# Will this change to a Trainium2 kernel pass its check?

The kernel runs 3 model parts in a row (ditl, santa, persimmon) on the 8 cores of one Trainium2 chip. It is written with Tile and Bass and kept as a source tree under src/, which a build step joins into one file. The check builds it, runs it in the instruction-level simulator with the race detector on, and compares the outputs with a reference. The source before the change passes.

## The change

~~~diff
--- a/src/common/norm.py
+++ b/src/common/norm.py
@@ -1,4 +1,4 @@
-from src.common.types import ADD, MUL, POW, SUB
+from src.common.types import ADD, BF16, MUL, POW, SUB
 def stats(nc, s, x, work, i):
     return s.dve.up(nc.vector.bn_stats(out=work[:, 6 * i : 6 * i + 6], in_=x))
 def normalise(nc, s, out, x, work, groups, eps, minus_half, rows=slice(0, 128)):
@@ -15,11 +15,13 @@
             for i, part in enumerate(x)]
 def chunks(x):
     return [x[:, i : i + 512] for i in range(0, x.shape[1], 512)]
+def places(env, first, n):
+    return [(env.arena.bank(first + 2 * (k // 8) + (k % 8 > 4)).bitcast(BF16)[:, at * 128 : (at + 1) * 128]) for k in range(n) for at in ((k % 8) % 5,)]
 def turn(nc, s, banks, cols, ident, ready):
     for k, (dst, src) in enumerate(zip(banks, cols)):
         if k % 4 == 0:
             nc.tensor.wait_ge(s.dve.sem, ready[k // 4])
         last = nc.tensor.transpose(dst, src, ident)
-        if (k + 1) % 4 == 0:
+        if k % 8 in (4, 7):
             yield s.pe.up(last)
 
--- a/src/ditl/layer.py
+++ b/src/ditl/layer.py
@@ -62,10 +62,10 @@
         attention.run(env, m)
         for g, mix in enumerate((m.mix0, m.mix1)):
             exchange.scatter(cc, 5, m.mixes[:, :, g, :], mix[:], "R p (S i) -> S p R i", wait=g == 1, acquire=m.mixes[:])
-        warm.up(env, 6, 7)
+        warm.up(env, 4, 7)
         mod.columns(env, m, 1, 1)
         mod.gate(env, m, 0, 0)
-        warm.up(env, 4, 7)
+        warm.up(env, 8, 7)
 def feed_forward_half(env, load_next):
     m = env.ditl
     out.run(env, m)
--- a/src/ditl/ln.py
+++ b/src/ditl/ln.py
@@ -1,17 +1,17 @@
 from src.common import norm
 from src.common.section import section
-from src.common.types import ACT, ADD, BF16, MUL
+from src.common.types import ACT, ADD, MUL
 from src.ditl import config as cfg
 def turned(env, m, s, x):
     nc, c = env.nc, env.consts
     ready = norm.normalise(nc, s, m.xn[:], norm.chunks(x), m.work, 2, cfg.EPS, c.minus_half)
-    banks = [env.arena.bank(2 + k // 4).bitcast(BF16)[:, (k % 4) * 128 : (k % 4 + 1) * 128] for k in range(8)]
+    banks = norm.places(env, 2, 8)
     return banks, list(norm.turn(nc, s, banks, [m.xn[:, k * 128 : (k + 1) * 128] for k in range(8)], c.ident[:], ready))
 def modulated(env, m, s, out, banks, first):
     nc = env.nc
     for k in range(8):
         shift, scale = (m.cols[:, i + k : i + k + 1] for i in (first, first + 8))
-        if k < 4:
+        if k < 5:
             s.dve.up(nc.vector.tensor_scalar(out=out[:, k, :], in0=banks[k], scalar1=scale, scalar2=shift, op0=MUL, op1=ADD))
         else:
             s.act.up(nc.scalar.activation(out[:, k, :], banks[k], ACT.Identity, bias=shift, scale=scale))
--- a/src/persimmon/keys.py
+++ b/src/persimmon/keys.py
@@ -1,20 +1,23 @@
 from src.common.groups import Groups
 from src.common.section import section
 from src.common.types import BF16
-def turn(env, m, j, banks=(0, 1, 2, 3)):
-    nc, a, c, kr = env.nc, env.arena, env.consts, env.stream.get(f"c_k{j}")
-    with section(env, f"c_keys{j}", j % 2) as s:
+def turn(env, m, banks=(0, 1, 2, 3)):
+    nc, a, c = env.nc, env.arena, env.consts
+    with section(env, "c_keys") as s:
         groups = Groups(env, s, banks)
-        for n in range(4):
+        for n in range(12):
+            kr = env.stream.get(f"c_k{n // 4}")
+            pair = kr[:, 2 * (n % 4) : 2 * (n % 4) + 2, :]
             def matmuls(bank):
                 for i in range(8):
-                    src = kr[:, 2 * n + i // 4, (i % 4) * 128 : (i % 4 + 1) * 128]
-                    last = nc.tensor.transpose(bank.bitcast(BF16)[:, i * 128 : (i + 1) * 128], src, c.ident[:])
+                    last = nc.tensor.transpose(bank.bitcast(BF16)[:, i * 128 : (i + 1) * 128], pair[:, i // 4, (i % 4) * 128 : (i % 4 + 1) * 128], c.ident[:])
                 return last
-            eng, up, copy = ((nc.vector, s.dve, nc.vector.tensor_copy), (nc.scalar, s.act, nc.scalar.copy))[n % 2]
-            out = kr[:, 2 * n : 2 * n + 2, :].rearrange("p g f -> p (g f)")
-            groups.run(matmuls, (eng, up, lambda bank: [copy(out, bank.bitcast(BF16))]))
-        s.free(s.pe, kr, c.ident, *a.banks(*banks))
-        s.free(s.dve, kr, *a.banks(*banks))
-        s.free(s.act, kr, *a.banks(*banks))
+            eng, up, copy = ((nc.vector, s.dve, nc.vector.tensor_copy), (nc.scalar, s.act, nc.scalar.copy))[n % 2 and n < 11]
+            groups.run(matmuls, (eng, up, lambda bank: [copy(pair.rearrange("p g f -> p (g f)"), bank.bitcast(BF16))]))
+            if n % 4 == 3:
+                for up in (s.pe, s.dve, s.act):
+                    s.free(up, kr)
+        s.free(s.pe, c.ident, *a.banks(*banks))
+        s.free(s.dve, *a.banks(*banks))
+        s.free(s.act, *a.banks(*banks))
 
--- a/src/persimmon/layer.py
+++ b/src/persimmon/layer.py
@@ -5,8 +5,8 @@
     m = env.persimmon = env.arena.table("c", plan.TABLE)
     prepare.load(env, m)
     prepare.coefficients(env, m)
-def turn_keys(env, part):
-    keys.turn(env, env.persimmon, part)
+def turn_keys(env):
+    keys.turn(env, env.persimmon)
 def load_projection(env, i):
     weights.projection(env, i)
 def load_values(env, js):
--- a/src/santa/layer.py
+++ b/src/santa/layer.py
@@ -38,17 +38,15 @@
         attention.run(env, m)
         for g, mix in ((1, m.mix1), (0, m.mix0)):
             exchange.scatter(cc, 3, m.mixes[:, :, :, 64 * g : 64 * g + 48], mix[:], "R p h (S i) -> S p R h i", wait=g == 0, acquire=m.mixes[:])
-    warm.up(env, 20, 3)
+    warm.up(env, 32, 3)
     at = {name: env.pack_b.at[name][0] for name in env.pack_b.at}
     with tc.collective(replica_groups=ALL, shared_outs=[env.y0_all[:, :, :], m.h2s1[:]], sems=2) as cc:
         ditl.finish(env, cc, 1)
         out.run(env, m, x, (at["g_m"], at["b_m"]))
         exchange.gather(cc, 0, m.h2s1[:], m.h2[:, 1], "R p k i -> S p R k i")
     env.b_up = at["b_up"]
-    out.add_bias(env, m)
-    for j in range(3):
-        persimmon.turn_keys(env, j)
-    warm.up(env, 14, 7)
+    persimmon.turn_keys(env)
+    warm.up(env, 4, 7)
 def down(env, cc, slot, g, nb):
     m = env.santa
     part = ffn.down(env, m, g, nb)
@@ -70,6 +68,8 @@
         for part in range(4):
             ffn.up(env, m, 1, part, env.b_up, hold_pool=part == 0)
             stream.pause()
+            if part == 1:
+                out.add_bias(env, m)
             if part == 0:
                 exchange.gather(cc, 6, m.h2s0[:], m.h2[:, 0], "R p k i -> S p R k i")
         ditl.store(env, (0,))
--- a/src/santa/ln.py
+++ b/src/santa/ln.py
@@ -10,12 +10,12 @@
         for i in range(2):
             norm.stats(nc, s, x[:, i * 512 : (i + 1) * 512], m.work, i)
         ready = norm.normalise(nc, s, m.xn[:], norm.chunks(x), m.work, 2, cfg.EPS, c.minus_half)[-1]
-        banks = [a.bank(k // 4).bitcast(BF16)[:, (k % 4) * 128 : (k % 4 + 1) * 128] for k in range(8)]
+        banks = norm.places(env, 0, 8)
         one, two = norm.turn(nc, s, banks, [m.xn[:, k:1024:8] for k in range(8)], c.ident[:], [ready] * 2)
-        for eng, up, n, lo, copy in ((nc.vector, s.dve, one, 0, nc.vector.tensor_copy), (nc.scalar, s.act, two, 4, nc.scalar.copy)):
+        for i, (eng, up, n, lo, hi, copy) in enumerate(((nc.vector, s.dve, one, 0, 5, nc.vector.tensor_copy), (nc.scalar, s.act, two, 5, 8, nc.scalar.copy))):
             eng.wait_ge(s.pe.sem, n)
-            src = halves(a.bank(lo // 4).bitcast(BF16)[:, 0:512].rearrange("p (k t) -> p k t", k=4))
-            up.up(copy(m.xt[:, :, lo : lo + 4, :], src))
+            src = halves(a.bank(i).bitcast(BF16)[:, 0 : (hi - lo) * 128].rearrange("p (k t) -> p k t", k=hi - lo))
+            up.up(copy(m.xt[:, :, lo:hi, :], src))
         nc.scalar.preload_act_table(ACT.Exp)
         s.free(s.dve, x, m.xn, m.work, m.xt, c.minus_half, *a.banks(0))
         s.free(s.act, m.xt, *a.banks(0))
@@ -24,11 +24,11 @@
 def second(env, m, s, cols):
     nc, c, a = env.nc, env.consts, env.arena
     ready = norm.normalise(nc, s, m.xn2[:], norm.chunks(m.x1), m.work, 4, cfg.EPS, c.minus_half)
-    banks = [a.bank(k // 4).bitcast(BF16)[:, (k % 4) * 128 : (k % 4 + 1) * 128] for k in range(16)]
+    banks = norm.places(env, 0, 16)
     for b, n in enumerate(norm.turn(nc, s, banks, [m.xn2[:, k * 128 : (k + 1) * 128] for k in range(16)], c.ident[:], ready)):
         eng = (nc.vector, nc.scalar)[b % 2]
         eng.wait_ge(s.pe.sem, n)
-        for k in range(4 * b, 4 * b + 4):
+        for k in range(8 * (b // 2) + 5 * (b % 2), 8 * (b // 2) + (5, 8)[b % 2]):
             gain, bias = (m.cols[:, i + k : i + k + 1] for i in cols)
             out, src = m.h2[:, :, k, :], banks[k].rearrange("p (g i) -> p g i", g=2)[:, :, 0:48]
             if b % 2 == 0:
--- a/src/santa/out.py
+++ b/src/santa/out.py
@@ -32,9 +32,12 @@
     with section(env, "b_bd", 0) as s:
         for nb in range(4):
             part = slice(nb * 512, (nb + 1) * 512)
-            last = bias.start(nc, a.bank(4 + nb), c.ones, m.brow, 2 + nb // 2, slice(nb % 2 * 512, (nb % 2 + 1) * 512), stop=True)
+            bank = a.bank(6 + nb % 2)
+            if nb > 1:
+                nc.tensor.wait_ge(s.dve.sem, nb - 1)
+            last = bias.start(nc, bank, c.ones, m.brow, 2 + nb // 2, slice(nb % 2 * 512, (nb % 2 + 1) * 512), stop=True)
             nc.vector.wait_ge(s.pe.sem, s.pe.up(last))
-            s.dve.up(nc.vector.tensor_tensor(out=m.x1[:, part], in0=a.bank(4 + nb), in1=m.x1[:, part], op=ADD))
-        s.free(s.pe, m.brow, c.ones, *a.banks(4, 5, 6, 7))
-        s.free(s.dve, m.x1, *a.banks(4, 5, 6, 7))
+            s.dve.up(nc.vector.tensor_tensor(out=m.x1[:, part], in0=bank, in1=m.x1[:, part], op=ADD))
+        s.free(s.pe, m.brow, c.ones, *a.banks(6, 7))
+        s.free(s.dve, m.x1, *a.banks(6, 7))
 
~~~

## Review

The diff moves out.add_bias in src/santa/layer.py from before the key turns to inside the feed-forward loop, after part 1. What stands around both places and between them?

~~~text
$ cat -n src/santa/layer.py | sed -n '1,80p'
1	from src.common import exchange, warm
2	from src.common.types import ALL
3	from src.ditl import layer as ditl
4	from src.persimmon import layer as persimmon
5	from src.persimmon import weights as persimmon_weights
6	from src.santa import attention, ffn, fold, ln, out, plan, qkv, weights
7	def load(env):
8	    env.santa = env.arena.table("b", plan.TABLE)
9	    env.pack_b = fold.load(env, env.santa)
10	    env.nc.vector.memset(env.santa.mixes[:], 0.0)
11	def early(env):
12	    nc, m = env.nc, env.santa
13	    env.pack_b.turn(nc, env.arena.bank(3), env.consts.ident)
14	    fold.bias(env, m)
15	    weights.out(env, range(4))
16	def attention_half(env):
17	    tc, m, x = env.tc, env.santa, env.ditl.y
18	    warm.up(env, 6, 7)
19	    ln.first(env, m, x)
20	    env.pack_b.out(env.nc, m.cols[:], "b_q", "b_m")
21	    fold.bias_out(env, m)
22	    with tc.collective(replica_groups=ALL, shared_outs=[m.xs0[:], m.xs1[:], m.kvs[:], m.mixes[:]], sems=4) as cc:
23	        exchange.gather(cc, 0, m.xs1[:], m.xt[:, 1], "R p k i -> S p R k i")
24	        qkv.keys_values(env, m)
25	        exchange.gather(cc, 2, m.kvs[:], m.kv[:], "R p k t -> S p R k t")
26	        exchange.gather(cc, 1, m.xs0[:], m.xt[:, 0], "R p k i -> S p R k i")
27	        env.stream.hold()
28	        weights.out(env, range(4, 8))
29	        weights.up(env, (0, 1))
30	        out.load(env, m)
31	        persimmon.load(env)
32	        env.stream.hold()
33	        weights.up(env, (2, 3))
34	        persimmon_weights.keys(env)
35	        warm.up(env, 12, 3)
36	        qkv.queries(env, m)
37	        qkv.order(env, m)
38	        attention.run(env, m)
39	        for g, mix in ((1, m.mix1), (0, m.mix0)):
40	            exchange.scatter(cc, 3, m.mixes[:, :, :, 64 * g : 64 * g + 48], mix[:], "R p h (S i) -> S p R h i", wait=g == 0, acquire=m.mixes[:])
41	    warm.up(env, 20, 3)
42	    at = {name: env.pack_b.at[name][0] for name in env.pack_b.at}
43	    with tc.collective(replica_groups=ALL, shared_outs=[env.y0_all[:, :, :], m.h2s1[:]], sems=2) as cc:
44	        ditl.finish(env, cc, 1)
45	        out.run(env, m, x, (at["g_m"], at["b_m"]))
46	        exchange.gather(cc, 0, m.h2s1[:], m.h2[:, 1], "R p k i -> S p R k i")
47	    env.b_up = at["b_up"]
48	    out.add_bias(env, m)
49	    for j in range(3):
50	        persimmon.turn_keys(env, j)
51	    warm.up(env, 14, 7)
52	def down(env, cc, slot, g, nb):
53	    m = env.santa
54	    part = ffn.down(env, m, g, nb)
55	    exchange.scatter(cc, slot, getattr(m, f"z{nb}")[:], part[:], "R (S i) t f -> S (R i) t f", i=16)
56	def add_up(env, cc, slot, g, nb, which):
57	    m, dst = env.santa, env.y1[g][nb]
58	    y = ffn.add_up(env, m, g, nb, which, env.persimmon.work if g else None)
59	    exchange.to_core_0(env, cc, slot, [dst[r] for r in range(8)], y, dst)
60	def store(env, g, nb):
61	    cols = slice(nb * 512, (nb + 1) * 512)
62	    with exchange.on_core_0(env):
63	        env.nc.sync.dma_start(out=env.outs[1][384 * g : 384 * g + 384, cols].rearrange("(r i) f -> r i f", i=48), in_=env.y1[g][nb])
64	def block_1(env):
65	    tc, m, stream = env.tc, env.santa, env.stream
66	    stream.hold()
67	    weights.down(env)
68	    landing = [m.h2s0[:], m.z0[:], m.z1[:], m.z2[:], m.z3[:], env.y1[1][0:2]]
69	    with tc.collective(replica_groups=ALL, shared_outs=landing, sems=7) as cc:
70	        for part in range(4):
71	            ffn.up(env, m, 1, part, env.b_up, hold_pool=part == 0)
72	            stream.pause()
73	            if part == 0:
74	                exchange.gather(cc, 6, m.h2s0[:], m.h2[:, 0], "R p k i -> S p R k i")
75	        ditl.store(env, (0,))
76	        for nb in range(4):
77	            down(env, cc, nb, 1, nb)
78	            stream.pause()
79	            if nb == 0:
80	                ditl.store(env, (2,))
~~~

The lines show add_bias leaving the spot before turn_keys for the open collective of block_1, among ffn.up parts and after weights.down is queued. The diff has add_bias use m.brow and m.x1. Following env.arena.table("b", plan.TABLE): where do m.brow and m.x1 lie, and who shares those bytes?

~~~text
$ cat -n src/santa/plan.py | sed -n '1,70p'
1	from src.common.types import BF16, F32, KB
2	A = 4 * KB
3	T = A + 196 * KB
4	TABLE = {
5	    "wf": ([128, 8, 512], BF16, A + 44 * KB),
6	    "ga": ([128, 2, 2, 8], BF16, A + 58 * KB + 512),
7	    "ga32": ([128, 2, 2, 8], F32, A + 58 * KB + 576),
8	    "fold": ([128, 2, 256], F32, A + 59 * KB),
9	    "rows": ([44, 128], BF16, A + 96 * KB),
10	    "cols": ([128, 44], F32, T + 6688),
11	    "bias": ([128, 4], F32, T + 6880),
12	    "work": ([128, 64], F32, A + 8 * KB),
13	    "brow": ([128, 1024], BF16, A + 67 * KB),
14	    "xn": ([128, 1024], BF16, A + 6 * KB),
15	    "xt": ([128, 2, 8, 48], BF16, A + 40 * KB),
16	    "xs0": ([128, 8, 8, 48], BF16, A + 12 * KB),
17	    "xs1": ([128, 8, 8, 48], BF16, A + 18 * KB),
18	    "kv": ([128, 2, 96], BF16, A + 42 * KB),
19	    "kvs": ([128, 8, 2, 96], BF16, A + 24 * KB),
20	    "q": ([128, 2, 768], BF16, A + 28 * KB),
21	    "kt": ([128, 768], BF16, A + 31 * KB),
22	    "vt": ([128, 768], BF16, A + 32 * KB + 512),
23	    "v": ([128, 6, 128], BF16, A + 34 * KB),
24	    "mixes": ([128, 8, 2, 128], BF16, A + 36 * KB),
25	    "p": ([128, 3, 768], BF16, A + 44 * KB),
26	    "pt": ([128, 2, 768], BF16, A + 49 * KB),
27	    "mixq": ([128, 2, 128], BF16, A + 52 * KB),
28	    "nm": ([128, 12], F32, A + 52 * KB + 512),
29	    "sums": ([128, 12], F32, A + 52 * KB + 576),
30	    "rec": ([128, 12], F32, A + 52 * KB + 640),
31	    "mix0": ([128, 2, 384], BF16, A + 64 * KB),
32	    "mix1": ([128, 2, 384], BF16, A + 65 * KB + 512),
33	    "x1": ([128, 2048], F32, A + 12 * KB),
34	    "xn2": ([128, 2048], BF16, A + 20 * KB),
35	    "h2": ([128, 2, 16, 48], BF16, A + 24 * KB),
36	    "h2s1": ([128, 8, 16, 48], BF16, A + 40 * KB),
37	    "h2s0": ([128, 8, 16, 48], BF16, A + 52 * KB),
38	    "hid0": ([128, 8, 384], BF16, A + 28 * KB),
39	    "hid1": ([128, 8, 384], BF16, A + 34 * KB),
40	    "part0": ([128, 3, 512], BF16, A + 20 * KB),
41	    "part1": ([128, 3, 512], BF16, A + 23 * KB),
42	    "part2": ([128, 3, 512], BF16, A),
43	    **{f"z{i}": ([128, 3, 512], BF16, A + (64 + 3 * i) * KB) for i in range(4)},
44	    **{f"y{i}": ([128, 512], BF16, A + (4 + i) * KB) for i in range(4)},
45	}
~~~

Two placements matter: brow is at A+67 KB for 2 KB, while z1 starts at A + (64 + 3) KB, the same address, and z1 is in landing, shared by the collective opened at src/santa/layer.py line 69, before the moved add_bias. What does src/santa/out.py load into brow, and what does add_bias read from it?

~~~text
$ cat -n src/santa/out.py | sed -n '1,45p'
1	from src.common import bias, norm
2	from src.common.section import section
3	from src.common.types import ADD
4	from src.santa import ln
5	def load(env, m):
6	    halves = [env.ins[name][h : h + 1024] for name in ("santa_b_o", "santa_b_down") for h in (0, 1024)]
7	    bias.load(env.nc.sync, m.brow, halves)
8	def run(env, m, x, cols):
9	    nc, a, c = env.nc, env.arena, env.consts
10	    ws = [env.stream.get(f"b_o{j}") for j in range(8)]
11	    with section(env, "b_out", 1) as s:
12	        for nb in range(4):
13	            bank, part, half = a.bank(4 + nb), slice(nb * 512, (nb + 1) * 512), slice(nb % 2 * 512, (nb % 2 + 1) * 512)
14	            bias.start(nc, bank, c.ones, m.brow, nb // 2, half)
15	            for k in range(16):
16	                last = nc.tensor.matmul(bank, m.mixes[:, k // 2, k % 2, :], ws[k // 2][:, k % 2, part], start=False, stop=k == 15)
17	                if nb + k == 0:
18	                    env.stream.go(nc.tensor)
19	            nc.vector.wait_ge(s.pe.sem, s.pe.up(last))
20	            n = s.dve.up(nc.vector.tensor_tensor(out=m.x1[:, part], in0=bank, in1=x[:, half], op=ADD))
21	            nc.vector.wait_ge(s.dve.sem, n)
22	            norm.stats(nc, s, m.x1[:, part], m.work, nb)
23	        s.free(s.pe, *ws, m.mixes, m.brow, c.ones, *a.banks(4, 5, 6, 7))
24	        s.free(s.dve, x, *a.banks(4, 5, 6, 7))
25	        ln.second(env, m, s, cols)
26	        s.free(s.pe, m.xn2, c.ident, *a.banks(0, 2))
27	        s.free(s.dve, m.x1, m.xn2, m.work, m.cols, m.h2, *a.banks(0, 2))
28	        s.free(s.act, m.h2, m.cols, *a.banks(0, 2))
29	        s.free(s.pool, m.work, c.minus_half)
30	def add_bias(env, m):
31	    nc, a, c = env.nc, env.arena, env.consts
32	    with section(env, "b_bd", 0) as s:
33	        for nb in range(4):
34	            part = slice(nb * 512, (nb + 1) * 512)
35	            last = bias.start(nc, a.bank(4 + nb), c.ones, m.brow, 2 + nb // 2, slice(nb % 2 * 512, (nb % 2 + 1) * 512), stop=True)
36	            nc.vector.wait_ge(s.pe.sem, s.pe.up(last))
37	            s.dve.up(nc.vector.tensor_tensor(out=m.x1[:, part], in0=a.bank(4 + nb), in1=m.x1[:, part], op=ADD))
38	        s.free(s.pe, m.brow, c.ones, *a.banks(4, 5, 6, 7))
39	        s.free(s.dve, m.x1, *a.banks(4, 5, 6, 7))
~~~

out.run accumulates brow rows 0 and 1; add_bias reads rows 2 and 3 on PE, so brow must stay intact until the moved add_bias. Where are arena tables, banks, sections, frees and the waits of shared landings defined, and which lines of src/ touch brow or the z tiles?

~~~text
$ grep -rnE 'class Arena|def table|def banks?\b|def section|def free|def hold|def pause|def scatter|def gather|def start|brow|acquire|shared_outs|landing|f"z\{|z[0-3]\b|add_bias|tile_release|release_|def places|def up' src
src/ditl/layer.py:5:def start(env):
src/ditl/layer.py:24:    landing = [m.z0[:], m.z1[:], m.q[0:64, 0], m.q[64:128, 1], m.k[0:64, 0], m.k[64:128, 1], m.v[:, :, :, 0:64], m.mixes[:]]
src/ditl/layer.py:25:    with tc.collective(replica_groups=ALL, shared_outs=landing, sems=6) as cc:
src/ditl/layer.py:31:        exchange.gather(cc, 0, m.z0[:], m.part0[:], "R i f -> S R (i f)")
src/ditl/layer.py:50:                    exchange.scatter(cc, 1, dst[rows, h], own[rows].rearrange("p s (g i) -> p s g i", g=2), "R p S g i -> S p g R i", wait=last, acquire=dst[:])
src/ditl/layer.py:52:                    exchange.scatter(cc, 2, dst[rows, h], own[rows], "R p S t -> S p R t", wait=last, acquire=dst[:])
src/ditl/layer.py:54:        exchange.scatter(cc, 3, m.v[:, :, :, 0:64], m.vo[:].rearrange("p s (h f) -> p s h f", h=2), "R p S h f -> S p R h f", acquire=m.v[:])
src/ditl/layer.py:56:        exchange.gather(cc, 4, m.z1[:], m.part1[:], "R i f -> S R (i f)")
src/ditl/layer.py:64:            exchange.scatter(cc, 5, m.mixes[:, :, g, :], mix[:], "R p (S i) -> S p R i", wait=g == 1, acquire=m.mixes[:])
src/ditl/plan.py:25:    "brow": ([128, 1024], BF16, A + 76 * KB),
src/ditl/plan.py:39:    "z0": ([8, 2048], BF16, A + 84 * KB),
src/ditl/plan.py:40:    "z1": ([8, 4096], BF16, A + 88 * KB),
src/ditl/mod.py:31:    nc, c, n, z = env.nc, env.consts, TILES[part], (m.z0, m.z1)[part]
src/ditl/mod.py:51:            nc.tensor.matmul(bank, c.ones[0:8, :], m.z1[:, cols], start=True, stop=False)
src/ditl/mod.py:55:        s.free(s.pe, m.z1, m.bgate, c.ones, *a.banks(4, 5))
src/ditl/weights.py:16:def up(env, js):
src/ditl/ffn.py:6:def up(env, m):
src/ditl/ffn.py:30:            bias.start(nc, a.bank(nb), c.ones, m.brow, 2, slice(nb * 512, (nb + 1) * 512))
src/ditl/ffn.py:40:        s.free(s.pe, m.hid, m.brow, c.ones, *a.banks(0, 1))
src/ditl/qkv.py:5:    bias.load(env.nc.gpsimd, m.brow, [env.ins[name][:] for name in ("ditl_b_v", "ditl_b_o", "ditl_b_down")])
src/ditl/qkv.py:41:            bias.start(nc, ps, c.ones, m.brow, 0, cols)
src/ditl/qkv.py:47:        s.free(s.pe, m.h, m.brow, c.ones, *ws, *a.banks(6, 7))
src/ditl/out.py:19:            bias.start(nc, a.bank(nb), c.ones, m.brow, 1, cols)
src/ditl/out.py:27:        s.free(s.pe, *ws, m.mixes, m.brow, c.ones, *a.banks(0))
src/common/warm.py:2:def up(env, n, bank, which=0):
src/common/bias.py:4:def start(nc, bank, ones, rows, i, cols, stop=False):
src/common/section.py:6:    def up(self, inst, by=1):
src/common/section.py:15:    def free(self, count, *tensors, at=None):
src/common/section.py:18:def section(env, name, which=0):
src/common/arena.py:4:class Arena:
src/common/arena.py:18:    def table(self, layer, rows):
src/common/arena.py:23:    def bank(self, i, n=1):
src/common/arena.py:25:    def banks(self, *which):
src/common/stream.py:12:    def hold(self):
src/common/stream.py:14:    def pause(self):
src/common/exchange.py:7:def _land(cc, slot, inc, wait, acquire, sources=()):
src/common/exchange.py:11:        cc.wait_inc(cc.sems[slot], Due.total.pop(key), acquire=[acquire], acquire_for_writing=list(sources))
src/common/exchange.py:12:def gather(cc, slot, dst, src, pattern, wait=True, acquire=None):
src/common/exchange.py:14:    _land(cc, slot, inc, wait, dst if acquire is None else acquire)
src/common/exchange.py:15:def scatter(cc, slot, dst, src, pattern, wait=True, acquire=None, **sizes):
(63 lines in all)
~~~

The grep listed 40 of 63 lines, so it is not complete for brow; it located Arena in src/common/arena.py, section in src/common/section.py and landing waits in src/common/exchange.py. Following Arena.table and banks: are overlapping names one allocation or separately tracked tiles, and does banks(0) cover banks 0 and 1?

~~~text
$ cat -n src/common/arena.py | sed -n '1,45p'
1	from src.common.types import F32, KB, P
2	SLAB = 207 * KB
3	BANK = 512
4	class Arena:
5	    def __init__(self, nc, stack):
6	        self.nc = nc
7	        self.base = -(-nc.sbuf_base // 32) * 32
8	        self.slab = stack.enter_context(nc.sbuf_tensor("slab", [P, SLAB // 4], F32))
9	        assert nc.sbuf_base == self.base + SLAB
10	        pairs = [nc.alloc_psum_tensor(f"pair{i}", [P, 2, BANK], F32) for i in range(2)]
11	        self.psum = [pairs[0], pairs[0], pairs[1], pairs[1], *(nc.alloc_psum_tensor(f"bank{i}", [P, 1, BANK], F32) for i in range(4, 8))]
12	    def place(self, name, shape, dtype, at):
13	        size = 4 if dtype == F32 else 2
14	        for d in shape[1:]:
15	            size *= d
16	        assert at % 32 == 0 and at + size <= SLAB, (name, at, size)
17	        return self.nc.alloc_sbuf_tensor_at(name, list(shape), dtype, offset=self.base + at)
18	    def table(self, layer, rows):
19	        out = Table()
20	        for name, (shape, dtype, at) in rows.items():
21	            setattr(out, name, self.place(f"{layer}_{name}", shape, dtype, at))
22	        return out
23	    def bank(self, i, n=1):
24	        return self.psum[i][:, :, :] if n == 2 else self.psum[i][:, i % 2 if i < 4 else 0, :]
25	    def banks(self, *which):
26	        return list({id(self.psum[i]): self.psum[i] for i in which}.values())
27	class Table:
28	    pass
~~~

The 40 printed lines left the library's rule for shared_outs open: landing includes z1 and the collective is entered before the moved add_bias. In lib/concourse, where is collective defined, and which lines name shared_outs?

~~~text
$ grep -rnE 'shared_outs|def collective' lib/concourse
(library or docs, not printed)
~~~

Arena shows every table row placed at a fixed offset as its own tensor, so b_brow and b_z1 overlap, and banks(0) covers the pair 0 and 1. The library grep pointed to lib/concourse/tile.py line 2266 for the definition of collective. What does entry take of the shared_outs tensors, and does it order or refuse a later read of an overlapping one?

~~~text
$ cat -n lib/concourse/tile.py | sed -n '2266,2345p'
(library or docs, not printed)
~~~

Entry takes the shared_outs tensors through _collective_alloc and starts the barrier there, so z1 is taken before add_bias runs; those lines did not show what a later read of an overlapping tensor does. What do the docs state about tensors at overlapping offsets, release and reuse?

~~~text
$ grep -rnE 'overlap|alloc_sbuf_tensor_at|another tensor|same bytes|stale|shared_outs' docs
(library or docs, not printed)
~~~

The docs grep pointed to docs/trainium-docs/programming-models/02-tile.md lines 48, 62, 87 and 154, of which line 154, on critical sections with done=, counts alloc_sbuf_tensor_at tensors on shared bytes under different names as aliases, and line 87 wants a tile that other cores write to be listed by the signal that allows it, through release= or shared_outs (for remote_sem_update, synchronizes= too). Hazard one: brow read after z1 is handed over. Hazard two: banks 6 and 7. What do the docs state about a read after the handover?

~~~text
$ cat -n docs/trainium-docs/programming-models/02-tile.md | sed -n '80,159p'
(library or docs, not printed)
~~~

The docs want the signal that allows other cores' writes into a tile to list that tile, and for sections with done= they say that Tile orders accesses to such aliases outside a critical body and at its edges; a peer's z1 send is permitted by the entry barrier. Following down and add_up in src/santa/layer.py: does any wait on peers after add_bias stand before the z1 scatter?

~~~text
$ cat -n src/santa/layer.py | sed -n '64,110p'
64	def block_1(env):
65	    tc, m, stream = env.tc, env.santa, env.stream
66	    stream.hold()
67	    weights.down(env)
68	    landing = [m.h2s0[:], m.z0[:], m.z1[:], m.z2[:], m.z3[:], env.y1[1][0:2]]
69	    with tc.collective(replica_groups=ALL, shared_outs=landing, sems=7) as cc:
70	        for part in range(4):
71	            ffn.up(env, m, 1, part, env.b_up, hold_pool=part == 0)
72	            stream.pause()
73	            if part == 0:
74	                exchange.gather(cc, 6, m.h2s0[:], m.h2[:, 0], "R p k i -> S p R k i")
75	        ditl.store(env, (0,))
76	        for nb in range(4):
77	            down(env, cc, nb, 1, nb)
78	            stream.pause()
79	            if nb == 0:
80	                ditl.store(env, (2,))
81	            else:
82	                persimmon.load_projection(env, nb - 1)
83	            if nb > 1:
84	                add_up(env, cc, 2 + nb, 1, nb - 2, nb % 2)
85	def block_0(env):
86	    tc, m, c, stream = env.tc, env.santa, env.persimmon, env.stream
87	    with tc.collective(replica_groups=ALL, shared_outs=[c.hs[:], c.xr[:], env.y1[1][2:4], m.z0[:], m.z1[:]], sems=6) as cc:
88	        ffn.up(env, m, 0, 0, env.b_up)
89	        stream.pause()
90	        ditl.store(env, (1, 3))
91	        add_up(env, cc, 1, 1, 2, 1)
92	        add_up(env, cc, 2, 1, 3, 0)
93	        ffn.up(env, m, 0, 1, env.b_up)
94	        stream.pause()
95	        persimmon.load_values(env, (0,))
96	        persimmon.norm(env)
97	        persimmon.share(env, cc, 0, 5)
98	        ffn.up(env, m, 0, 2, env.b_up)
99	        stream.pause()
100	        ffn.up(env, m, 0, 3, env.b_up)
101	        stream.pause()
102	        persimmon.project(env)
103	        persimmon.load_values(env, (1, 2))
104	        persimmon.rotate(env)
105	        down(env, cc, 3, 0, 0)
106	        stream.pause()
107	        persimmon.load_output(env)
108	        store(env, 1, 0)
109	        down(env, cc, 4, 0, 1)
110	        stream.pause()
~~~

Lines 76 to 84 put z1's scatter at nb 1 and the first add_up at nb 2, so add_up orders nothing before z1's scatter; a wait for every peer's z0 before the z1 send could still cover brow. Following exchange.scatter, called by down: does it wait for z0 arrivals there, and on which engine?

~~~text
$ cat -n src/common/exchange.py | sed -n '1,50p'
1	from contextlib import contextmanager
2	from concourse import mybir
3	from concourse.replica_groups import get_cc_xor_peer_info
4	from src.common.types import CORES
5	class Due:
6	    total = {}
7	def _land(cc, slot, inc, wait, acquire, sources=()):
8	    key = (id(cc), slot)
9	    Due.total[key] = Due.total.get(key, 0) + inc
10	    if wait:
11	        cc.wait_inc(cc.sems[slot], Due.total.pop(key), acquire=[acquire], acquire_for_writing=list(sources))
12	def gather(cc, slot, dst, src, pattern, wait=True, acquire=None):
13	    inc = cc.remote_dma_broadcast_einops(dst, src, remote_sem=cc.sems[slot], repeat=pattern)
14	    _land(cc, slot, inc, wait, dst if acquire is None else acquire)
15	def scatter(cc, slot, dst, src, pattern, wait=True, acquire=None, **sizes):
16	    inc = cc.remote_dma_broadcast_einops(dst, src, remote_sem=cc.sems[slot], rearrange=pattern, sizes=sizes or None)
17	    _land(cc, slot, inc, wait, dst if acquire is None else acquire)
18	def to_core_0(env, cc, slot, dst, src, whole):
19	    for arm in env.tc.SwitchCoreId([mybir.EngineType.Pool], n=128):
20	        rank = arm.logical % CORES
21	        peers = [get_cc_xor_peer_info(arm.logical - rank + r, r, node_id_4=arm.node_id_4) for r in range(CORES)]
22	        to = peers[rank]
23	        cc.remote_dma(dst[rank], src, remote_sem=cc.sems[slot], pid=to.peer_pid, routing_id=to.peer_routing_id, dma_engine_mask=to.peer_dma_mask)
24	        if rank == 0:
25	            cc.wait_inc(cc.sems[slot], sum(p.peer_dma_mask.bit_count() for p in peers), acquire=[whole])
26	def from_core_7(env, cc, slot, dst, src):
27	    for arm in env.tc.SwitchCoreId([mybir.EngineType.Pool], n=128):
28	        rank = arm.logical % CORES
29	        peers = [get_cc_xor_peer_info(arm.logical - rank + 7, 7 ^ r, node_id_4=arm.node_id_4) for r in range(CORES)]
30	        for r, to in enumerate(peers if rank == 7 else ()):
31	            cc.remote_dma(dst, src(r), remote_sem=cc.sems[slot], pid=to.peer_pid, routing_id=to.peer_routing_id, dma_engine_mask=to.peer_dma_mask)
32	        cc.wait_inc(cc.sems[slot], peers[rank].peer_dma_mask.bit_count(), acquire=[dst])
33	@contextmanager
34	def on_core_0(env):
35	    with env.tc.If(env.pid == 0):
36	        yield
~~~

Exchange shows scatter sending and then calling cc.wait_inc for z0 before down sends z1; its engine was not shown. The earlier grep pointed to lib/concourse/tile.py lines 671 and 692, the collective's class. Does its text order wait_inc before later sends?

~~~text
$ cat -n lib/concourse/tile.py | sed -n '656,735p'
(library or docs, not printed)
~~~

A comment in the class text (line 716) ties its field for the last wait that Pool executes to block_collective=True, and exchange.py line 11 passes no such argument, so z0's wait likely runs off Pool and holds back no z1 send. What class of result does the check give? Bodies of section, Groups, stream, bias.load and ffn stay unread.

## Verdict

1. The change moves add_bias from before block_1 into its collective, after ffn.up part 1. It also regroups PSUM transposes and merges the key sections.
2. plan.py line 13 puts brow at A+67 KB for 2 KB; line 43 puts z1 at A+67 KB for 3 KB. Tile sees aliases (arena.py lines 17 to 21), but a peer's write is allowed by the entry barrier that lists z1 (santa/layer.py lines 68 and 69).
3. Before, PE read brow rows 2 and 3 ahead of that entry, so the barrier covered the read. Now the read follows it.
4. Heaviest risk: a peer's z1 scatter (layer.py lines 55 and 77, nb 1) against this core's brow read. add_up starts at nb 2 (lines 83 and 84), too late. The z0 wait (exchange.py line 11) lacks block_collective=True, so Pool likely does not hold z1's send for it. The h2s0 gather is traced before add_bias. No line read orders the peer's write after the read: it should fire as a race, likely with correct bytes in simulated time.
5. Banks 6 and 7: the bank of step nb-2 is reused after DVE count nb-1, which closes reuse inside add_bias. Use by ffn.up is open, weighed low.
6. Transposes: five times 128 bf16 columns fit a bank, and banks(0) covers its pair (arena.py lines 10, 11 and 26). Closed for placement.
7. Merged keys: free, Groups and stream.get were not read. Open, weighed below the race.

Forecast: data race.

## The check

~~~text
tile_stack_ditl_santa_persimmon.py: 50 modules, 1743 lines
E   concourse.bass_interp.WorkerRaceCondition: Worker process crashed during simulation: 1 (exit code 1), 2 (exit code 1), 3 (exit code 1), 4 (exit code 1), 6 (exit code 1), 7 (exit code 1), 8 (exit code 1)
E   Worker 1 raised bass_rust.RaceCondition: Multi-core race on timed_kernel/b_z1_1302: prior op issued by core 0, current op issued by core 4 (detected on core 0)
E   WRITE(timed_kernel/b_z1_1302) without proper synchronization with prior op READ(timed_kernel/b_brow_1271) which is core 0 PE instruction #1397, but this WRITE is only synchronized with core 0 PE instructions through #1232.
E   Prior Instruction I-3117 :  PE Matmult wait:S[DMAHOSTGEN3_88]>=80 out=[dt.float32@bank6_set:[[512, 128], [1, 512]]] in=[dt.bfloat16@timed_kernel/b_brow_1271_set+65536:[[1024, 1], [1, 512]], dt.bfloat16@timed_kernel/const_ones_169_set+8192:[[128, 1], [1, 128]]] start_tensor_calc=True stop_tensor_calc=True tile_size=(32, 128) tile_position=(64, 0)  update:S[pe0]++1 layer=timed_kernel
E   Current Instruction I-3320 :  PL RemoteDMABroadcastHostgenTriggerAnt wait:S[DMAHOSTGEN0_88]>=96 out=[dt.bfloat16@timed_kernel/b_z1_1302_set:[[1536, 128], [1, 1536]]] in=[dt.bfloat16@timed_kernel/b_part1_1299_set:[[1536, 128], [1, 1536]]] contiguous_bytes=3072 remote_sem=133 remote_sem_name=collective_5_88 local_sem_update=SyncUpdate(sync_type='semaphore', id=155, ant_name='DMAHOSTGEN2_88', update_mode='sem-add-imm', update_value=16, update_reg=None) src_stride_d=4194304 src_stride_i=262144 src_stride_j=0 dst_stride_s=4194304 dst_stride_i=262144 dst_stride_j=0 dim_i=16 dim_j=1 dst_shared=False cce=0 cce_dtype=0 replica_group_size=8 port_peer_only=False  layer=timed_kernel
E   Prior READ AP: PhysicalAccessPattern(ap=[[1024, 1], [1, 512]], offset=65536, dtype=dt.bfloat16, dynamic_ap_info=None, memref='timed_kernel/b_brow_1271', memsetref='timed_kernel/b_brow_1271_set', shape_register=None, bass_ap=None)
E   Current WRITE AP: PhysicalAccessPattern(ap=[[1536, 16], [1, 1536]], offset=98304, dtype=dt.bfloat16, dynamic_ap_info=None, memref='timed_kernel/b_z1_1302', memsetref='timed_kernel/b_z1_1302_set', shape_register=None, bass_ap=None)
E   Shadow view of prior READ:1793
E   Shadow view of current WRITE:1856
E   Prior Instruction Traceback:
E     File "test_sim_stack_ditl_santa_persimmon.py", line 1161, in test_tile_stack_ditl_santa_persimmon
E       _rtest()
E     File "test_sim_stack_ditl_santa_persimmon.py", line 867, in test_tile_stack_ditl_santa_persimmon
E       _ret = tile_stack_ditl_santa_persimmon_kernel(tc, ins, outs)
E     File "src/main.py:23, in tile_stack_ditl_santa_persimmon_kernel
E       schedule__run(env)
E     File "src/schedule.py:9, in schedule__run
E       santa_layer__block_1(env)
E     File "src/santa/layer.py:72, in santa_layer__block_1
E       santa_out__add_bias(env, m)
E     File "src/santa/out.py:38, in santa_out__add_bias
E       last = common_bias__start(nc, bank, c.ones, m.brow, 2 + nb // 2, slice(nb % 2 * 512, (nb % 2 + 1) * 512), stop=True)
E     File "src/common/bias.py:6, in common_bias__start
E       return nc.tensor.matmul(bank, ones[p, 0 : bank.shape[0]], rows[p, cols], start=True, stop=stop)
E   Current Instruction Traceback:
E     File "test_sim_stack_ditl_santa_persimmon.py", line 1161, in test_tile_stack_ditl_santa_persimmon
E       _rtest()
E     File "test_sim_stack_ditl_santa_persimmon.py", line 867, in test_tile_stack_ditl_santa_persimmon
E       _ret = tile_stack_ditl_santa_persimmon_kernel(tc, ins, outs)
E     File "src/main.py:23, in tile_stack_ditl_santa_persimmon_kernel
E       schedule__run(env)
E     File "src/schedule.py:9, in schedule__run
E       santa_layer__block_1(env)
E     File "src/santa/layer.py:77, in santa_layer__block_1
E       santa_layer__down(env, cc, nb, 1, nb)
E     File "src/santa/layer.py:53, in santa_layer__down
E       common_exchange__scatter(cc, slot, getattr(m, f"z{nb}")[:], part[:], "R (S i) t f -> S (R i) t f", i=16)
E     File "src/common/exchange.py:16, in common_exchange__scatter
E       inc = cc.remote_dma_broadcast_einops(dst, src, remote_sem=cc.sems[slot], rearrange=pattern, sizes=sizes or None)
E     File "concourse/tile.py", line 989, in remote_dma_broadcast_einops
E     File "concourse/bass.py", line 830, in remote_dma_broadcast_einops
E   (The other workers' errors are in this exception's `raised`, and on stderr.)
1 failed
~~~

## Finding the cause

The message answers the class: a race between core 0's PE read of b_brow at partition 64 and core 4's Pool send into b_z1. A place for brow is needed that stays intact from out.load to add_bias and lies outside block_1's landing. Which offsets do the plans and the stream place across src/?

~~~text
$ grep -rnE KB src
src/ditl/plan.py:1:from src.common.types import BF16, F32, KB
src/ditl/plan.py:2:A = 4 * KB
src/ditl/plan.py:5:    "x1": ([128, 1024], F32, A + 2 * KB),
src/ditl/plan.py:6:    "xn": ([128, 1024], BF16, A + 6 * KB),
src/ditl/plan.py:7:    "work": ([128, 64], F32, A + 8 * KB),
src/ditl/plan.py:8:    "own": ([128, 32], F32, A + 8 * KB + 256),
src/ditl/plan.py:9:    "cond": ([1, 128], BF16, A + 40 * KB),
src/ditl/plan.py:10:    "th": ([1, 128], F32, A + 41 * KB),
src/ditl/plan.py:11:    "srow": ([1, 128], BF16, A + 42 * KB),
src/ditl/plan.py:12:    "sc": ([128, 1], BF16, A + 8 * KB + 448),
src/ditl/plan.py:13:    "cols": ([128, 48], F32, A + 8 * KB + 480),
src/ditl/plan.py:14:    "bmod": ([128, 96], F32, A + 8 * KB + 672),
src/ditl/plan.py:15:    "rows": ([96, 128], BF16, A + 9 * KB + 32),
src/ditl/plan.py:16:    "part0": ([16, 128], BF16, A + 9 * KB + 288),
src/ditl/plan.py:17:    "part1": ([32, 128], BF16, A + 9 * KB + 544),
src/ditl/plan.py:18:    "y": ([128, 1024], BF16, A + 10 * KB),
src/ditl/plan.py:19:    "pt": ([128, 2, 8, 512], BF16, A + 12 * KB),
src/ditl/plan.py:20:    "hid": ([128, 32, 128], BF16, A + 28 * KB),
src/ditl/plan.py:21:    "h": ([128, 8, 128], BF16, A + 28 * KB),
src/ditl/plan.py:22:    "qo": ([128, 8, 128], BF16, A + 30 * KB),
src/ditl/plan.py:23:    "ko": ([128, 8, 128], BF16, A + 32 * KB),
src/ditl/plan.py:24:    "vo": ([128, 8, 128], BF16, A + 34 * KB),
src/ditl/plan.py:25:    "brow": ([128, 1024], BF16, A + 76 * KB),
src/ditl/plan.py:26:    "q": ([128, 2, 2, 8, 64], BF16, A + 44 * KB),
src/ditl/plan.py:27:    "k": ([128, 2, 8, 128], BF16, A + 48 * KB),
src/ditl/plan.py:28:    "v": ([128, 8, 2, 65], BF16, A + 52 * KB),
src/ditl/plan.py:29:    "mw": ([128, 4, 128], BF16, A + 54 * KB + 256),
src/ditl/plan.py:30:    "mixq": ([128, 8, 128], BF16, A + 55 * KB + 256),
src/ditl/plan.py:31:    "rec": ([128, 4, 4], F32, A + 57 * KB + 256),
src/ditl/plan.py:32:    "mix0": ([128, 512], BF16, A + 58 * KB),
src/ditl/plan.py:33:    "mix1": ([128, 512], BF16, A + 59 * KB),
src/ditl/plan.py:34:    "mixes": ([128, 8, 2, 64], BF16, A + 60 * KB),
src/ditl/plan.py:35:    "h2": ([128, 8, 128], BF16, A + 62 * KB),
src/ditl/plan.py:36:    "gate0": ([128, 1024], F32, A + 68 * KB),
src/ditl/plan.py:37:    "gate1": ([128, 1024], F32, A + 72 * KB),
src/ditl/plan.py:38:    "tmp": ([128, 1024], F32, A + 80 * KB),
src/ditl/plan.py:39:    "z0": ([8, 2048], BF16, A + 84 * KB),
src/ditl/plan.py:40:    "z1": ([8, 4096], BF16, A + 88 * KB),
src/ditl/plan.py:41:    "bgate": ([1, 2, 1024], BF16, A + 96 * KB),
src/common/arena.py:1:from src.common.types import F32, KB, P
(112 lines in all)
~~~

That list stopped at 40 of 112 lines, so it did not show the stream or the persimmon offsets. The diff's persimmon/layer.py names its plan.TABLE. Which bytes does the persimmon table use, and where can it overlap a new place for brow?

~~~text
$ grep -rnE 'KB|:' src/persimmon/plan.py
1:from src.common.types import BF16, F32, KB
2:A = 4 * KB
3:T = A + 196 * KB
5:    "xn": ([128, 2048], BF16, A + 34 * KB),
6:    "h": ([128, 16, 48], BF16, A + 38 * KB),
7:    "hs": ([128, 16, 48], BF16, A + 40 * KB),
8:    "t": ([128, 768], F32, A),
9:    "qkv": ([48, 3, 4, 64], F32, A),
10:    "qd": ([48, 4, 2, 64], BF16, A + 3 * KB),
11:    "v": ([48, 4, 64], BF16, A + 39 * KB + 512),
12:    "rot": ([48, 2, 4, 64], F32, A + 26 * KB),
13:    "t2": ([48, 2, 4, 64], F32, A + 10 * KB),
14:    "sel": ([128, 192, 8], F32, A + 40 * KB),
15:    "px": ([128, 24, 9, 8], BF16, A + 46 * KB),
16:    "rec": ([128, 192], F32, A + 50 * KB),
17:    "u": ([128, 192], BF16, A + 51 * KB),
18:    "vp": ([64, 192], F32, A + 34 * KB),
19:    "mixes": ([128, 8, 2, 48], BF16, A + 36 * KB + 512),
20:    "ys": ([48, 8, 256], BF16, A),
21:    "bias": ([48, 3, 256], BF16, T),
22:    "base": ([48, 256], F32, T + 1536),
23:    "xr": ([48, 256], BF16, T + 2560),
24:    "bo": ([48, 256], BF16, T + 3072),
25:    "y": ([48, 256], BF16, T + 2560),
26:    "qm": ([128, 24, 2, 8], BF16, T + 4096),
27:    "s9": ([128, 24, 9], F32, T + 4864),
28:    "p9": ([128, 24, 9], BF16, T + 5728),
29:    "e9": ([128, 24, 9], F32, A + 34 * KB + 768),
30:    "small": ([128, 4, 32], F32, A + 35 * KB + 608),
31:    "mix": ([128, 2, 48], BF16, A + 9 * KB + 256),
32:    "gb": ([128, 2, 16], BF16, A + 9 * KB + 448),
33:    "gains": ([48, 2, 64], BF16, A + 9 * KB + 512),
34:    "angle": ([48, 2, 16], BF16, A + 9 * KB + 768),
35:    "cf": ([48, 2, 64], F32, T + 3584),
36:    "sf": ([48, 2, 32], F32, A + 8 * KB + 512),
37:    "work": ([128, 32], F32, A + 8 * KB + 768),
38:    "ss": ([48, 24], F32, A + 9 * KB),
39:    "newc": ([48, 2, 4, 16], F32, T + 6176),
~~~

Persimmon's rows leave A+52 to A+196 KB unused, and A+8 KB 512 to A+10 KB carry its small coefficients. Santa's z0 to z3 cover A+64 to A+76 KB, so a place above or a gap is sought. Where do stream buffers and y1, named in the landing, lie?

~~~text
$ grep -rnE 'KB|slot|place\(|y1 ?=|y0_all ?=|\.y1\b' src/common
src/common/arena.py:1:from src.common.types import F32, KB, P
src/common/arena.py:2:SLAB = 207 * KB
src/common/arena.py:12:    def place(self, name, shape, dtype, at):
src/common/arena.py:21:            setattr(out, name, self.place(f"{layer}_{name}", shape, dtype, at))
src/common/stream.py:1:from src.common.types import BF16, KB
src/common/stream.py:2:SLOT = 8 * KB
src/common/stream.py:4:RING = 104 * KB
src/common/stream.py:5:CACHE = 80 * KB
src/common/stream.py:9:        self.sems = [env.tc.alloc_semaphore(f"slot{i}") for i in range(SLOTS + 3)]
src/common/stream.py:23:    def load(self, name, shape, srcs, slot):
src/common/stream.py:24:        at = RING + slot * SLOT if slot < SLOTS else CACHE + (slot - SLOTS) * SLOT
src/common/stream.py:25:        t = self.env.arena.place(f"w_{name}", shape, BF16, at)
src/common/stream.py:26:        parts, done, sem = srcs(t), {}, self.sems[slot]
src/common/consts.py:2:from src.common.types import ADD, AX, BF16, F32, KB, P
src/common/env.py:8:        self.y0_all = self.nc.dram_tensor("y0_all", [8, 128, 1024], BF16)
src/common/env.py:9:        self.y1 = [self.nc.dram_tensor(f"y1_{g}", [4, 8, 48, 512], BF16) for g in range(2)]
src/common/exchange.py:7:def _land(cc, slot, inc, wait, acquire, sources=()):
src/common/exchange.py:8:    key = (id(cc), slot)
src/common/exchange.py:11:        cc.wait_inc(cc.sems[slot], Due.total.pop(key), acquire=[acquire], acquire_for_writing=list(sources))
src/common/exchange.py:12:def gather(cc, slot, dst, src, pattern, wait=True, acquire=None):
src/common/exchange.py:13:    inc = cc.remote_dma_broadcast_einops(dst, src, remote_sem=cc.sems[slot], repeat=pattern)
src/common/exchange.py:14:    _land(cc, slot, inc, wait, dst if acquire is None else acquire)
src/common/exchange.py:15:def scatter(cc, slot, dst, src, pattern, wait=True, acquire=None, **sizes):
src/common/exchange.py:16:    inc = cc.remote_dma_broadcast_einops(dst, src, remote_sem=cc.sems[slot], rearrange=pattern, sizes=sizes or None)
src/common/exchange.py:17:    _land(cc, slot, inc, wait, dst if acquire is None else acquire)
src/common/exchange.py:18:def to_core_0(env, cc, slot, dst, src, whole):
src/common/exchange.py:23:        cc.remote_dma(dst[rank], src, remote_sem=cc.sems[slot], pid=to.peer_pid, routing_id=to.peer_routing_id, dma_engine_mask=to.peer_dma_mask)
src/common/exchange.py:25:            cc.wait_inc(cc.sems[slot], sum(p.peer_dma_mask.bit_count() for p in peers), acquire=[whole])
src/common/exchange.py:26:def from_core_7(env, cc, slot, dst, src):
src/common/exchange.py:31:            cc.remote_dma(dst, src(r), remote_sem=cc.sems[slot], pid=to.peer_pid, routing_id=to.peer_routing_id, dma_engine_mask=to.peer_dma_mask)
src/common/exchange.py:32:        cc.wait_inc(cc.sems[slot], peers[rank].peer_dma_mask.bit_count(), acquire=[dst])
src/common/types.py:14:KB = 1024
~~~

The stream's ring starts at slab 104 KB and its cache at 80 KB, that is A+76 KB, and y1 lies in DRAM. In the printed ditl plan no row starts below A+2 KB, so A to A+2 KB is a candidate. Who else places memory there, and which code uses santa part2 and persimmon t, qkv, qd and ys?

~~~text
$ grep -rnE 'place\(|arena\.table|alloc_sbuf|sbuf_tensor|part2|\{which\}|part\{|\bm\.t\b|\bc\.t\b|[mc]\.qkv\b|[mc]\.qd\b|[mc]\.ys\b|TILE_AT|"t"|"qkv"|"qd"|"ys"' src
src/ditl/layer.py:22:    m = env.ditl = env.arena.table("a", plan.TABLE)
src/common/arena.py:8:        self.slab = stack.enter_context(nc.sbuf_tensor("slab", [P, SLAB // 4], F32))
src/common/arena.py:12:    def place(self, name, shape, dtype, at):
src/common/arena.py:17:        return self.nc.alloc_sbuf_tensor_at(name, list(shape), dtype, offset=self.base + at)
src/common/arena.py:21:            setattr(out, name, self.place(f"{layer}_{name}", shape, dtype, at))
src/common/stream.py:25:        t = self.env.arena.place(f"w_{name}", shape, BF16, at)
src/common/consts.py:22:    nc, c = env.nc, env.arena.table("const", TABLE)
src/santa/layer.py:8:    env.santa = env.arena.table("b", plan.TABLE)
src/santa/layer.py:114:    with tc.collective(replica_groups=ALL, shared_outs=[c.mixes[:], c.ys[:], m.z2[:], m.z3[:], env.y1[0][:, :, :, :]], sems=8) as cc:
src/santa/plan.py:42:    "part2": ([128, 3, 512], BF16, A),
src/santa/ffn.py:30:    part = (m.part0, m.part1, m.part2, m.part0)[nb] if g else (m.part0, m.part1)[nb % 2]
src/persimmon/proj.py:6:    ws = [env.stream.get(f"c_w{n}") for n in "qkv"]
src/persimmon/proj.py:18:                dst = m.qkv[:, first : first + rows].rearrange("p i h d -> p (i h d)")
src/persimmon/proj.py:21:        s.free(s.dve, m.qkv, m.bias, *a.banks(2))
src/persimmon/layer.py:5:    m = env.persimmon = env.arena.table("c", plan.TABLE)
src/persimmon/layer.py:31:    turns.place(env, m)
src/persimmon/layer.py:41:    exchange.to_core_0(env, cc, slot, [m.ys[:, r, :] for r in range(8)], m.y[:], m.ys[:])
src/persimmon/plan.py:8:    "t": ([128, 768], F32, A),
src/persimmon/plan.py:9:    "qkv": ([48, 3, 4, 64], F32, A),
src/persimmon/plan.py:10:    "qd": ([48, 4, 2, 64], BF16, A + 3 * KB),
src/persimmon/plan.py:20:    "ys": ([48, 8, 256], BF16, A),
src/persimmon/ln.py:16:        t = m.t[:].rearrange("p (k t) -> p k t", k=16)
src/persimmon/ln.py:21:        s.free(s.dve, *x, m.xn, m.work, m.t, m.h, m.gb, *a.banks(0))
src/persimmon/weights.py:10:    n = "qkv"[i]
src/persimmon/prepare.py:6:    for i, n in enumerate("qkv"):
src/persimmon/rotate.py:6:    v, rot, t2 = m.qkv[:, 0:2], m.rot[:], m.t2[:]
src/persimmon/rotate.py:23:        s.dve.up(tt(out=m.qd[:], in0=q4, in1=r[:, 0:4].unsqueeze(2).unsqueeze(3).broadcast_to([48, 4, 2, 64]), op=MUL))
src/persimmon/rotate.py:31:        s.dve.up(nc.vector.tensor_copy(m.v[:], m.qkv[:, 2]))
src/persimmon/rotate.py:32:        s.free(s.dve, m.qkv, m.rot, m.t2, m.ss, m.qd, m.v, m.newc, m.cf, m.sf, c.parity)
src/persimmon/rotate.py:34:def place(env, m):
src/persimmon/rotate.py:39:            last = nc.tensor.transpose(t[:, h, :], m.qd[:, h].rearrange("p a d -> p (a d)"), c.ident[0:48, 0:48])
src/persimmon/rotate.py:49:        s.free(s.pe, m.qd, m.newc, c.ident, c.pairs, *a.banks(0, 2))
src/build.py:20:    return SRC.parent / (module.replace(".", "/") + ".py")
src/build.py:47:        self.prefix = "" if name == "src.main" else name.removeprefix("src.").replace(".", "_") + "__"
src/build.py:181:    def place(name):
src/build.py:186:                place(x)
src/build.py:191:            place(name)
src/build.py:195:        where.append((len(out), name.replace(".", "/") + ".py"))
~~~

No arena placement besides the ditl, santa, persimmon and const tables and the stream was printed; t serves persimmon/ln.py, part2 serves ffn.py at nb 2. The pattern KB could have missed a ditl row placed at A alone, on lines 3 or 4. Do those lines hold one?

~~~text
$ cat -n src/ditl/plan.py | sed -n '1,8p'
1	from src.common.types import BF16, F32, KB
2	A = 4 * KB
3	TABLE = {
4	    "x": ([128, 1024], BF16, A),
5	    "x1": ([128, 1024], F32, A + 2 * KB),
6	    "xn": ([128, 1024], BF16, A + 6 * KB),
7	    "work": ([128, 64], F32, A + 8 * KB),
8	    "own": ([128, 32], F32, A + 8 * KB + 256),
~~~

Consts.py line 22 places a const table whose offsets were not printed, and the new row for brow must miss it. Where do the const rows lie in relation to A, which is slab 4 KB?

~~~text
$ cat -n src/common/consts.py | sed -n '1,40p'
1	from concourse import mybir
2	from src.common.types import ADD, AX, BF16, F32, KB, P
3	TABLE = {
4	    "ident": ([P, P], BF16, 0),
5	    "ones": ([P, P], BF16, 256),
6	    "blocks": ([P, 4, P], BF16, 512),
7	    "causal": ([P, P], BF16, 1536),
8	    "causal_t": ([P, P], BF16, 1792),
9	    "ident32": ([P, P], F32, 2048),
10	    "ones32": ([P, P], F32, 2560),
11	    "minus_half": ([P, 1], F32, 3072),
12	    "sixteen": ([P, 16], F32, 3104),
13	    "fold": ([P, 3, 48], BF16, 3168),
14	    "eight": ([P, 8], F32, 3456),
15	    "first8": ([P, 8], BF16, 3488),
16	    "stack": ([P, 64], BF16, 3520),
17	    "pairs": ([48, 24], F32, 3648),
18	    "parity": ([48, 2], F32, 3744),
19	}
20	NEG = -(2.0**100)
21	def build(env):
22	    nc, c = env.nc, env.arena.table("const", TABLE)
23	    env.consts = c
24	    pick, eq = nc.gpsimd.affine_select, mybir.AluOpType.is_equal
25	    nc.gpsimd.memset(c.ones32[:], 1.0)
26	    pick(out=c.ident32[:], in_=c.ones32[:], pattern=[[-1, P]], compare_op=eq, fill=0.0, base=0, channel_multiplier=1)
27	    nc.gpsimd.memset(c.ones[:], 1.0)
28	    pick(out=c.ident[:], in_=c.ones[:], pattern=[[-1, P]], compare_op=eq, fill=0.0, base=0, channel_multiplier=1)
29	    nc.gpsimd.memset(c.minus_half[:], -0.5)
30	    return c
31	def build_rest(env):
32	    nc, c = env.nc, env.consts
33	    pick, eq, ge = nc.gpsimd.affine_select, mybir.AluOpType.is_equal, mybir.AluOpType.is_ge
34	    for b in range(4):
35	        for lo in (0, 64):
36	            pick(out=c.blocks[lo : lo + 64, b, :], in_=c.ones[lo : lo + 64, :], pattern=[[0, P]], compare_op=eq, fill=0.0, base=-b, channel_multiplier=1)
37	    for mask, step in ((c.causal, 1), (c.causal_t, -1)):
38	        nc.gpsimd.memset(mask[:], 0.0)
39	        pick(out=mask[:], in_=mask[:], pattern=[[step, P]], compare_op=ge, fill=NEG, base=0, channel_multiplier=-step)
40	    nc.gpsimd.memset(c.fold[:], 0.0)
~~~

Line 4 of src/ditl/plan.py places ditl x at A for 2 KB, and the const rows printed end below slab 4 KB, so x is the earlier tenant of the candidate. Who in src/ditl reads or writes x, and is x used or awaited after santa's attention_half begins?

~~~text
$ grep -rnE '\b(m|a|ditl)\.x\b|\bx\b.*=.*m\.|def finish|def store|def [a-z_]+\(.*\bx\b' src/ditl
src/ditl/layer.py:11:        (nc.sync, nc.scalar)[i % 2].dma_start(out=m.x[p : p + n, :], in_=rows)
src/ditl/layer.py:82:def finish(env, cc, slot):
src/ditl/layer.py:85:def store(env, parts):
src/ditl/ln.py:5:def turned(env, m, s, x):
src/ditl/ln.py:22:            norm.stats(nc, s, m.x[:, i * 512 : (i + 1) * 512], m.work, i)
src/ditl/ln.py:23:        banks, _ = turned(env, m, s, m.x)
src/ditl/ln.py:24:        s.free(s.dve, m.x, m.xn, m.work, c.minus_half)
src/ditl/out.py:5:def residual(env, m, s, out, x, nb, bank, gate):
src/ditl/out.py:25:            residual(env, m, s, m.x1, m.x, nb, a.bank(nb), m.gate0)
src/ditl/out.py:28:        s.free(s.dve, m.tmp, m.x, m.x1, m.gate0, m.work, *a.banks(0))
~~~

The grep showed ditl x loaded in layer.py line 11, read in ln.py lines 22 and 23, last in out.py line 25, and freed on DVE at line 28; it printed no use from the santa half. Does moving brow to A, outside every landing printed for block_1, remove the race?

The detector names core 0's PE matmul reading b_brow (santa/out.py line 38) against core 4's Pool send into b_z1 (santa/layer.py line 53). brow lies at A+67 KB for 2 KB and z1 at A+67 KB for 3 KB (santa/plan.py lines 13 and 43). Entry of block_1's collective opens z1 to peers' writes at layer.py line 69 before the change, line 67 after it. The change moved add_bias below that entry, to lines 71 and 72, so the barrier no longer covers its reads; core 4's write is synchronized only through PE instruction 1232, and the read is 1397. The wait_inc for z0 executes nothing itself and does not hold back the z1 send. At A, the tenants printed are ditl x, done in ditl/out.py, then santa part2 and persimmon t, qkv and ys, ordered locally or by a later entry.

~~~diff
--- a/src/santa/plan.py
+++ b/src/santa/plan.py
@@ -10,7 +10,7 @@
     "cols": ([128, 44], F32, T + 6688),
     "bias": ([128, 4], F32, T + 6880),
     "work": ([128, 64], F32, A + 8 * KB),
-    "brow": ([128, 1024], BF16, A + 67 * KB),
+    "brow": ([128, 1024], BF16, A),
     "xn": ([128, 1024], BF16, A + 6 * KB),
     "xt": ([128, 2, 8, 48], BF16, A + 40 * KB),
     "xs0": ([128, 8, 8, 48], BF16, A + 12 * KB),
~~~

The check likely passes: brow stays intact at A from out.load to add_bias, z1's landing no longer covers it, and part2 reuses A after add_bias. A remaining risk is an unread fault in the merged key section.

~~~text
tile_stack_ditl_santa_persimmon.py: 50 modules, 1743 lines
Relative error of output 0 in the simulator: 2.339e-03
Relative error of output 1 in the simulator: 4.615e-03
Relative error of output 2 in the simulator: 4.877e-03
1 passed
~~~

## Why

Until the patch, brow and z1 in src/santa/plan.py both began at A+67 KB, and the landing of block_1's collective lists z1. The change moved add_bias in src/santa/layer.py from before that collective to a point inside it. The failing run reported a RaceCondition on core 0: core 4's send into b_z1 was synchronized with core 0's PE instructions only through #1232, while the matmul reading b_brow was #1397. Moving only brow, to A, gave "1 passed" with add_bias left inside. No run tried the move of add_bias apart from the other hunks.

In these versions, add_bias's read of brow held ahead of block_1's collective even with z1 on its bytes, raced inside it while they shared bytes, and held inside it once brow lay outside that collective's landing.

Read before the verdict: src/santa/layer.py:1-80, src/santa/plan.py:1-70, src/santa/out.py:1-45, src/common/arena.py:1-45, lib/concourse/tile.py:2266-2345, docs/trainium-docs/programming-models/02-tile.md:80-159, src/santa/layer.py:64-110, src/common/exchange.py:1-50, lib/concourse/tile.py:656-735.
